# Will this change to a Trainium2 kernel pass its check?

The kernel runs 3 model parts in a row (lintf, moonenc, read2) on the 8 cores of one Trainium2 chip. It is written with Tile and Bass and kept as a source tree under src/, which a build step joins into one file. The check builds it, runs it in the instruction-level simulator with the race detector on, and compares the outputs with a reference. The source before the change passes.

## The change

~~~diff
--- a/src/moonenc/attend.py
+++ b/src/moonenc/attend.py
@@ -63,6 +63,8 @@
     a, d = moved(l, i)
     pe.wait_ge(T.eva, a)
     pe.wait_ge(T.evd, d)
+    if i == 0:
+        pe.wait_ge(T.land_v[l], 16)
     out = banks.bank(K.pairs, 6)[:, i * 52 : (i + 1) * 52]
     mm.chain(pe, out, [(M.pT[:, i % 2, t, :], M.qkvA[:, t, 104:156]) for t in range(6)]).then_inc(T.va, 1)
 def divided(K, l):
--- a/src/moonenc/plan.py
+++ b/src/moonenc/plan.py
@@ -39,6 +39,7 @@
             setattr(self, n, tc.alloc_semaphore("m_" + n))
         self.land_qkv = [tc.alloc_semaphore(f"m_land_qkv{l}", fresh=True) for l in range(2)]
         self.land_qkv0, self.land_qkv1 = self.land_qkv
+        self.land_v = [tc.alloc_semaphore(f"m_land_v{l}", fresh=True) for l in range(2)]
         self.land_mix = [tc.alloc_semaphore(f"m_land_mix{l}", fresh=True) for l in range(2)]
         self.land_mix0, self.land_mix1 = self.land_mix
         self.out_qkv0, self.out_qkv1, self.out_mix0, self.out_mix1 = (tc.alloc_semaphore(f"m_out{n}") for n in range(4))
--- a/src/moonenc/project.py
+++ b/src/moonenc/project.py
@@ -31,6 +31,9 @@
     v = banks.bank(K.pairs, 4)[: C.OWN, : C.D].rearrange("p (h e) -> p h e", e=C.E)
     act.wait_ge(T.peA, pe0 + 5)
     act.activation(M.qkv[:, :, 2, :], v, AF.Copy).then_inc(T.acA, 1)
+    out = getattr(T, f"out_qkv{l}")
+    pool.wait_ge(T.acA, ac0 + 5)
+    exchange.scatter(pool, M.qkvA[:, :, 104:], M.qkv[:, :, 2, :], T.land_v[l], out, "R (i r) S c -> S (R r) i c", r=16)
     src = qk[:, :, :, :32].rearrange("p t h (m two) -> p two t h m", two=2)
     dst = M.qkv[:, :, 0:2, :32].rearrange("p h t (m two) -> p two t h m", two=2)
     cos, sin = (K.c.turn[:, :, n, :].unsqueeze(2).to_broadcast([C.OWN, 2, 8, 16]) for n in range(2))
@@ -42,7 +45,6 @@
         dve.wait_ge(T.dvA, dv0 + 8 + 2 * n)
         dve.tensor_tensor(dst[:, n], M.tmp[:, 2 * n], M.tmp[:, 2 * n + 1], op).then_inc(T.dvA, 1)
     pool.wait_ge(T.dvA, dv0 + 12)
-    pool.wait_ge(T.acA, ac0 + 5)
-    src = M.qkv[:].rearrange("p h t e -> p h (t e)")
-    exchange.scatter(pool, M.qkvA[:], src, T.land_qkv[l], getattr(T, f"out_qkv{l}"), "R (i r) S c -> S (R r) i c", r=16)
+    src = M.qkv[:, :, 0:2, :].rearrange("p h t e -> p h (t e)")
+    exchange.scatter(pool, M.qkvA[:, :, :104], src, T.land_qkv[l], out, "R (i r) S c -> S (R r) i c", r=16)
 
--- a/src/order.py
+++ b/src/order.py
@@ -9,9 +9,9 @@
     ("lm", "land_mix", 16), ("lm", "out_mix", 16), "m.up0", "m.b_up0",
     ("lm", "land_h3", 16), ("lm", "out_h", 64), "r.tab0", "m.wq0", "m.wk0", "m.wv0",
     ("lm", "land_p3", 16), ("lm", "out_p", 64), "m.wo0", "r.tab1",
-    ("mm", "land_qkv0", 16), ("mm", "out_qkv0", 16), "m.dn0", "m.wq1", "m.wk1", "m.wv1",
+    ("mm", "land_qkv0", 16), ("mm", "out_qkv0", 32), "m.dn0", "m.wq1", "m.wk1", "m.wv1",
     ("mm", "land_mix0", 16), ("mm", "out_mix0", 16), "r.tab2", ("mm", "peC", 3), "m.wo1", ("mm", "peC", 8), "m.up1", "m.b_up1",
-    ("mm", "land_qkv1", 16), ("mm", "out_qkv1", 16), "m.dn1", "r.tab3",
+    ("mm", "land_qkv1", 16), ("mm", "out_qkv1", 32), "m.dn1", "r.tab3",
     ("mm", "land_mix1", 16), ("mm", "out_mix1", 16), "r.tab4", "r.tab5", "r.gate", "r.up", "r.wd", "r.g_m", "r.g_out",
 )
 N = {name: n for n, name in enumerate(EARLY + FIRST + OWN + tuple(x for x in REST if isinstance(x, str)))}
--- a/src/read2/combine.py
+++ b/src/read2/combine.py
@@ -27,8 +27,8 @@
 def result(K):
     pe, act, dve, pool, R, T = K.pe, K.act, K.dve, K.pool, K.r, K.rm
     pe.wait_ge(T.dvC, 6)
-    pe.wait_ge(T.land_pk, 16)
     for n in range(2):
+        pe.wait_ge(T.land_pk1 if n else T.land_pk0, 16)
         at = slice(n * C.HALF, (n + 1) * C.HALF)
         acc = banks.bank(K.pairs, n)[: C.OWN, : C.HALF]
         mm.chain(pe, acc, [(R.mixer[:], R.pkA[:, at])]).then_inc(T.peC, 1)
--- a/src/read2/mlp.py
+++ b/src/read2/mlp.py
@@ -71,12 +71,13 @@
         if n == 0:
             dve.wait_ge(T.pe, 5)
             dve.tensor_copy(R.part[:, at], acc).then_inc(T.dv, 1)
+            pool.wait_ge(T.dv, 10)
         else:
             act.wait_ge(T.pe, 6)
             act.activation(R.part[:, at], acc, AF.Copy).then_inc(T.ac, 1)
-    pool.wait_ge(T.dv, 10)
-    pool.wait_ge(T.ac, 3)
-    exchange.scatter(pool, R.ptA[:], R.part[:], T.land_pt, T.sent, "R (S r) c -> S (R r) c", r=C.OWN)
+            pool.wait_ge(T.ac, 3)
+        mark = T.land_pt1 if n else T.land_pt0
+        exchange.scatter(pool, R.ptA[:, at], R.part[:, at], mark, T.sent, "R (S r) c -> S (R r) c", r=C.OWN)
 def residual(K):
     R, z = K.r, K.pairs[0][: C.OWN, :, : C.HALF]
     pe, one, cut = K.pe, K.c.ident[: C.OWN, : C.OWN], C.WIDE - C.HALF
@@ -86,8 +87,8 @@
 def total(K):
     pe, dve, pool, R, T = K.pe, K.dve, K.pool, K.r, K.rm
     z = K.pairs[0][: C.OWN, :, : C.HALF]
-    pe.wait_ge(T.land_pt, 16)
     for n in range(2):
+        pe.wait_ge(T.land_pt1 if n else T.land_pt0, 16)
         mm.chain(pe, z[:, n, :], [(K.c.pick[:, 80 : 80 + C.OWN], R.ptA[:, n * C.HALF : (n + 1) * C.HALF])], start=False).then_inc(T.pe, 1)
     inverse_rms(K, z[:, 0, :], z[:, 1, :], 10, 1, 6)
     wait_load(K, dve, "g_out")
--- a/src/read2/plan.py
+++ b/src/read2/plan.py
@@ -49,7 +49,7 @@
         self.mixer = z.put("mixer", [P, OWN], BF)
         self.fin = z.put("fin", [OWN, D], BF)
 NAMES = ("pe", "ac", "dv", "po", "fp", "fd", "fa", "sc", "mx", "ex", "tn", "ev", "va", "acc", "peC", "acC", "dvC", "sent")
-LANDS = ("h1", "pt", "h2", "st", "pk", "fin", "y0", "y1")
+LANDS = ("h1", "pt0", "pt1", "h2", "st", "pk0", "pk1", "fin", "y0", "y1")
 class Marks:
     def __init__(self, tc):
         for n in NAMES:
--- a/src/read2/readout.py
+++ b/src/read2/readout.py
@@ -106,6 +106,9 @@
     pool, R, T = K.pool, K.r, K.rm
     pool.wait_ge(T.acc, 2 * C.GROUPS)
     exchange.scatter(pool, R.stA[:], R.stat[:], T.land_st, T.sent, "R (S r) c -> S r R c", r=C.OWN)
-    pool.wait_ge(T.acc, 2 * C.GROUPS + 2)
-    exchange.scatter(pool, R.pkA[:], R.pack[:], T.land_pk, T.sent, "R (S r) c -> S (R r) c", r=C.OWN)
+    for n in range(2):
+        at = slice(n * C.HALF, (n + 1) * C.HALF)
+        pool.wait_ge(T.acc, 2 * C.GROUPS + 1 + n)
+        mark = T.land_pk1 if n else T.land_pk0
+        exchange.scatter(pool, R.pkA[:, at], R.pack[:, at], mark, T.sent, "R (S r) c -> S (R r) c", r=C.OWN)
 
--- a/src/schedule.py
+++ b/src/schedule.py
@@ -73,9 +73,9 @@
         read2.leave(K)
         K.sp.wait_ge(K.rm.land_fin, 16)
         K.sp.sem_inc(K.gone2, 1)
-        for n in ("qkv0", "qkv1", "mix0", "mix1"):
-            K.pool.wait_ge(getattr(K.mm, "out_" + n), 16)
-        K.pool.wait_ge(K.rm.sent, 16 * 8)
+        for n, sends in (("qkv0", 2), ("qkv1", 2), ("mix0", 1), ("mix1", 1)):
+            K.pool.wait_ge(getattr(K.mm, "out_" + n), 16 * sends)
+        K.pool.wait_ge(K.rm.sent, 16 * 10)
         K.pool.sem_inc(K.end2, 1)
     nc.sync.dma_start(outs[2][:, :], K.r.finA[:])
 
~~~

## Review

The diff splits the qkv, pt and pk exchanges into two sends each and adds waits on new semaphores. This read asks how src/moonenc/project.py orders the activation, the vector work and the one send before the change, and which semaphores it counts.

~~~text
$ cat -n src/moonenc/project.py | sed -n '1,60p'
1	from src.common import banks, exchange
2	from src.common.names import AF, OP
3	from src.common.stream import RING
4	from src.moonenc import config as C
5	from src.moonenc import normed
6	from src.order import N
7	def tables(K):
8	    pool, c, M = K.pool, K.c, K.mm
9	    for n in ("cos", "sin"):
10	        pool.wait_ge(K.ring[N["m." + n] % RING], 16 * (N["m." + n] // RING + 1))
11	    pool.tensor_scalar(c.turn[:, 0], c.turn_raw[:], C.SCALE, None, OP.mult).then_inc(M.vec, 1)
12	    pool.tensor_copy(c.turn[:, 1], c.turn_raw[:]).then_inc(M.vec, 1)
13	def sums(K, l):
14	    pe, M, T = K.pe, K.m, K.mm
15	    for n, name in enumerate("qkv"):
16	        load = N[f"m.w{name}{l}"]
17	        pe.wait_ge(K.ring[load % RING], 16 * (load // RING + 1))
18	        out = banks.bank(K.pairs, 2 + n)[: C.OWN, : C.D]
19	        for b in normed.ORDER:
20	            if n == 0:
21	                normed.wait_block(K, b, T.acA, T.dvA, l * C.AC_A, l * C.DV_A)
22	            last = pe.matmul(out, M.hT[:, b, :], M.w[name][:, b, :], start=b == 0, stop=b == 3)
23	        last.then_inc(T.peA, 1)
24	def turn_by_position(K, l):
25	    act, dve, pool, M, T = K.act, K.dve, K.pool, K.m, K.mm
26	    pe0, ac0, dv0 = l * C.PE_A, l * C.AC_A, l * C.DV_A
27	    qk = K.pairs[1][: C.OWN, :, : C.D].rearrange("p t (h e) -> p t h e", e=C.E)
28	    for n in range(2):
29	        act.wait_ge(T.peA, pe0 + 3 + n)
30	        act.activation(M.qkv[:, :, n, 32:], qk[:, n, :, 32:], AF.Copy, scale=C.SCALE if n == 0 else 1.0).then_inc(T.acA, 1)
31	    v = banks.bank(K.pairs, 4)[: C.OWN, : C.D].rearrange("p (h e) -> p h e", e=C.E)
32	    act.wait_ge(T.peA, pe0 + 5)
33	    act.activation(M.qkv[:, :, 2, :], v, AF.Copy).then_inc(T.acA, 1)
34	    src = qk[:, :, :, :32].rearrange("p t h (m two) -> p two t h m", two=2)
35	    dst = M.qkv[:, :, 0:2, :32].rearrange("p h t (m two) -> p two t h m", two=2)
36	    cos, sin = (K.c.turn[:, :, n, :].unsqueeze(2).to_broadcast([C.OWN, 2, 8, 16]) for n in range(2))
37	    dve.wait_ge(T.vec, 2)
38	    dve.wait_ge(T.acA, ac0 + 4)
39	    for n, (part, table) in enumerate(((0, cos), (1, sin), (1, cos), (0, sin))):
40	        dve.tensor_tensor(M.tmp[:, n], src[:, part], table, OP.mult).then_inc(T.dvA, 1)
41	    for n, op in enumerate((OP.subtract, OP.add)):
42	        dve.wait_ge(T.dvA, dv0 + 8 + 2 * n)
43	        dve.tensor_tensor(dst[:, n], M.tmp[:, 2 * n], M.tmp[:, 2 * n + 1], op).then_inc(T.dvA, 1)
44	    pool.wait_ge(T.dvA, dv0 + 12)
45	    pool.wait_ge(T.acA, ac0 + 5)
46	    src = M.qkv[:].rearrange("p h t e -> p h (t e)")
47	    exchange.scatter(pool, M.qkvA[:], src, T.land_qkv[l], getattr(T, f"out_qkv{l}"), "R (i r) S c -> S (R r) i c", r=16)
~~~

Lines 44 to 47 of project.py show one send after dvA reaches dv0+12 and acA reaches ac0+5; the v copy on line 33 is the third acA increment of its function. This grep asks which lines define exchange.scatter and which use exchange.

~~~text
$ grep -rnE 'exchange|def scatter' src
src/schedule.py:3:from src.common import banks, exchange, stream
src/schedule.py:39:    exchange.gather(K.pool, y0[:, :, :], K.l.y[:], K.rm.land_y0, K.rm.sent, "R p f -> S R p f")
src/schedule.py:40:    exchange.gather(K.pool, y1[:, :, :], K.m.y[:], K.rm.land_y1, K.rm.sent, "R p f -> S R p f")
src/common/exchange.py:1:def scatter(pool, dst, src, recv, local, pattern, **sizes):
src/moonenc/project.py:1:from src.common import banks, exchange
src/moonenc/project.py:47:    exchange.scatter(pool, M.qkvA[:], src, T.land_qkv[l], getattr(T, f"out_qkv{l}"), "R (i r) S c -> S (R r) i c", r=16)
src/moonenc/attend.py:1:from src.common import banks, exchange, mm, softmax, warm
src/moonenc/attend.py:77:    exchange.scatter(pool, M.mixA[:], M.mix[:], T.land_mix[l], getattr(T, f"out_mix{l}"), "R (S r) i e -> S (i r) R e", r=16)
src/read2/readout.py:1:from src.common import banks, exchange, mm, softmax
src/read2/readout.py:108:    exchange.scatter(pool, R.stA[:], R.stat[:], T.land_st, T.sent, "R (S r) c -> S r R c", r=C.OWN)
src/read2/readout.py:110:    exchange.scatter(pool, R.pkA[:], R.pack[:], T.land_pk, T.sent, "R (S r) c -> S (R r) c", r=C.OWN)
src/read2/mlp.py:1:from src.common import banks, exchange, mm, norm
src/read2/mlp.py:33:    exchange.gather(pool, R.h1A[:], R.h1[:], T.land_h1, T.sent, "R r c -> S (R r) c")
src/read2/mlp.py:79:    exchange.scatter(pool, R.ptA[:], R.part[:], T.land_pt, T.sent, "R (S r) c -> S (R r) c", r=C.OWN)
src/read2/mlp.py:97:    exchange.gather(pool, R.h2A[:], R.h2[:], T.land_h2, T.sent, "R r c -> S (R r) c")
src/read2/combine.py:1:from src.common import banks, exchange, mm
src/read2/combine.py:43:    exchange.gather(pool, R.finA[:], R.fin[:], T.land_fin, T.sent, "R r c -> S (R r) c")
src/lintf/mix.py:1:from src.common import banks, exchange, mm
src/lintf/mix.py:84:    exchange.scatter(pool, L.mixA[:], L.mixT[:].rearrange("p s i r -> p s (i r)"), M.land_mix, M.out_mix, "R p S f -> S p R f")
src/lintf/mlp.py:1:from src.common import banks, exchange, mm
src/lintf/mlp.py:52:    exchange.scatter(pool, dst, src, getattr(M, f"land_p{p}"), M.out_p, "R (S r) i c -> S (R r) i c", r=16)
src/lintf/merge.py:1:from src.common import banks, exchange, mm, norm, vectors
src/lintf/merge.py:80:        exchange.gather(pool, dst, src, getattr(M, f"land_h{p}"), M.out_h, "R p f -> S p R f")
src/lintf/late.py:1:from src.common import banks, exchange, gaps, mm
src/lintf/late.py:28:    exchange.scatter(pool, L.got[:, tiles, at], L.part[:, tiles, at], mark, M.out_b, "R (S r) i c -> S (R r) i c", r=16)
src/lintf/program.py:1:from src.common import banks, exchange, warm
src/lintf/program.py:12:    exchange.credit(K.pool, K.lm.ready, K.lm.out_ready)
~~~

The grep shows scatter defined in src/common/exchange.py, with rm.sent as the local mark of the y0, y1, h1, st, pk, pt, h2 and fin sends. This read asks which matmuls in src/moonenc/attend.py read qkvA, and in what order they wait on land_qkv and other marks.

~~~text
$ cat -n src/moonenc/attend.py | sed -n '1,80p'
1	from src.common import banks, exchange, mm, softmax, warm
2	from src.common.names import AF, OP, P
3	from src.moonenc import config as C
4	def heads(K, l):
5	    pe, act, dve, M, T = K.pe, K.act, K.dve, K.m, K.mm
6	    x, pe0 = M.qkvA, l * C.PE_B
7	    pe.wait_ge(T.land_qkv[l], 16)
8	    k0, k1, q0, q1 = (banks.half(K.pairs, n)[:52] for n in (4, 5, 7, 6))
9	    for out, tiles, cols in ((k0, range(3), slice(52, 104)), (k1, range(3, 6), slice(52, 104)), (q0, range(1), slice(0, 52)), (q1, range(1, 6), slice(0, 52))):
10	        pairs = [(out[:, n * P : (n + 1) * P], x[:, i, cols]) for n, i in enumerate(tiles)]
11	        mm.turn(pe, K.c.ident, pairs).then_inc(T.peB, 1)
12	    act.wait_ge(T.peB, pe0 + 2)
13	    act.activation(M.kT[:52, 384:], k1[:, :384], AF.Copy).then_inc(T.acB, 1)
14	    for n, (dst, src) in enumerate(((M.kT[:52, :384], k0[:, :384]), (M.qT[:52, :P], q0[:, :P]), (M.qT[:52, P:], q1[:, : 5 * P]))):
15	        dve.wait_ge(T.peB, pe0 + (1, 3, 4)[n])
16	        dve.tensor_copy(dst, src).then_inc(T.dvB, 1)
17	def moved(l, i):
18	    on_act = sum(t <= i for t in C.ON_ACT)
19	    return l * len(C.ON_ACT) + on_act, l * (6 - len(C.ON_ACT)) + i + 1 - on_act
20	def scores(K, l, i):
21	    pe, M, T = K.pe, K.m, K.mm
22	    if i < 2:
23	        pe.wait_ge(T.dvB, l * C.DV_B + 2 + i)
24	        pe.wait_ge(T.acB, l * C.AC_B + 1)
25	    if i >= 2:
26	        pe.wait_ge(T.ex, 6 * l + i - 1)
27	    for n in range(2):
28	        out = K.pairs[i % 2][:, n, :384]
29	        last = pe.matmul(out, M.qT[:, i * P : (i + 1) * P], M.kT[:, n * 384 : (n + 1) * 384], start=True, stop=True)
30	    last.then_inc(T.sc, 1)
31	def row_max(K, l, i):
32	    K.dve.wait_ge(K.mm.sc, 6 * l + i + 1)
33	    softmax.minus_max(K.dve, K.m.nm[:, i : i + 1], K.pairs[i % 2][:, :, :384]).then_inc(K.mm.mx, 1)
34	def weights(K, l, i):
35	    act, M, T = K.act, K.m, K.mm
36	    act.wait_ge(T.mx, 6 * l + i + 1)
37	    if i >= 2:
38	        act.wait_ge(T.tn, 6 * l + i - 1)
39	    pr = M.pr[:, i % 2, :].rearrange("p (n k) -> p n k", n=2)
40	    softmax.exps(act, pr, K.pairs[i % 2][:, :, :384], M.nm[:, i : i + 1], M.rs[:, i : i + 1]).then_inc(T.ex, 1)
41	def turned(K, l, i):
42	    pe, T = K.pe, K.mm
43	    pe.wait_ge(T.ex, 6 * l + i + 1)
44	    if i >= 2:
45	        a, d = moved(l, i - 2)
46	        pe.wait_ge(T.eva, a)
47	        pe.wait_ge(T.evd, d)
48	    out = banks.half(K.pairs, 4 + i % 2)
49	    pr = K.m.pr[:, i % 2, :]
50	    mm.turn(pe, K.c.ident, [(out[:, t * P : (t + 1) * P], pr[:, t * P : (t + 1) * P]) for t in range(6)]).then_inc(T.tn, 1)
51	def out_of_psum(K, l, i):
52	    T, src, dst = K.mm, banks.half(K.pairs, 4 + i % 2)[:, :768], K.m.pT[:, i % 2].rearrange("p t q -> p (t q)")
53	    engine = K.act if i in C.ON_ACT else K.dve
54	    engine.wait_ge(T.tn, 6 * l + i + 1)
55	    if i >= 2:
56	        engine.wait_ge(T.va, 6 * l + i - 1)
57	    if i in C.ON_ACT:
58	        K.act.activation(dst, src, AF.Copy).then_inc(T.eva, 1)
59	    else:
60	        K.dve.tensor_copy(dst, src).then_inc(T.evd, 1)
61	def values(K, l, i):
62	    pe, M, T = K.pe, K.m, K.mm
63	    a, d = moved(l, i)
64	    pe.wait_ge(T.eva, a)
65	    pe.wait_ge(T.evd, d)
66	    out = banks.bank(K.pairs, 6)[:, i * 52 : (i + 1) * 52]
67	    mm.chain(pe, out, [(M.pT[:, i % 2, t, :], M.qkvA[:, t, 104:156]) for t in range(6)]).then_inc(T.va, 1)
68	def divided(K, l):
69	    dve, pool, M, T = K.dve, K.pool, K.m, K.mm
70	    dve.wait_ge(T.ex, 6 * l + 6)
71	    dve.reciprocal(M.rs[:], M.rs[:]).then_inc(T.dvB, 1)
72	    dve.wait_ge(T.va, 6 * l + 6)
73	    dve.wait_ge(T.dvB, l * C.DV_B + 4)
74	    out = banks.bank(K.pairs, 6)[:, :312].rearrange("p (i e) -> p i e", e=52)
75	    dve.tensor_tensor(M.mix[:], out, M.rs[:].unsqueeze(2).to_broadcast([P, 6, 52]), OP.mult).then_inc(T.dvB, 1)
76	    pool.wait_ge(T.dvB, l * C.DV_B + 5)
77	    exchange.scatter(pool, M.mixA[:], M.mix[:], T.land_mix[l], getattr(T, f"out_mix{l}"), "R (S r) i e -> S (i r) R e", r=16)
78	def run(K, l):
79	    def spin(count):
80	        warm.spin(K.pe, K.c.ident, banks.bank(K.pairs, 7), count)
~~~

attend.py lines 7 to 11 read qkvA columns 0 to 104 after land_qkv, and line 67 reads columns 104 to 156 with no other landing wait. This read asks where src/moonenc/plan.py places qkv and qkvA and what else lies there.

~~~text
$ cat -n src/moonenc/plan.py | sed -n '1,70p'
1	from src.common.arena import Zone
2	from src.common.names import BF, F32, P
3	from src.moonenc.config import D, HB, HID, KB, KP, OWN
4	class Plan:
5	    def __init__(self, nc, y):
6	        z = Zone(nc, "turnw", "m")
7	        self.w = {n: z.put("w" + n, [KP, KB, D], BF) for n in "qkvo"}
8	        self.up = z.put("up", [KP + 1, KB, HID], BF)
9	        self.dn = z.put("dn", [P, HB, D], BF)
10	        z = Zone(nc, "wo", "m")
11	        self.qkvA = z.put("qkvA", [P, 6, 156], BF, at=12288)
12	        self.mixA = z.put("mixA", [OWN, 8, 52], BF)
13	        z = Zone(nc, "keep", "m", span=21696)
14	        self.x0 = y[:, :D]
15	        self.x = z.put("x", [OWN, D], F32)
16	        self.xh = z.put("xh", [OWN, D], BF)
17	        self.hT = z.put("hT", [KP, KB, OWN], BF)
18	        self.hM = z.put("hM", [KP + 1, KB, OWN], BF)
19	        self.qkv = z.put("qkv", [OWN, 8, 3, 52], BF)
20	        self.qT = z.put("qT", [P, 768], BF)
21	        self.kT = z.put("kT", [P, 768], BF)
22	        self.tmp = z.put("tmp", [OWN, 4, 2, 8, 16], F32)
23	        z.at -= 4096
24	        self.pr = z.put("pr", [P, 2, 768], BF)
25	        self.pT = z.put("pT", [P, 2, 6, P], BF)
26	        self.mix = z.put("mix", [P, 6, 52], BF)
27	        self.mT = z.put("mT", [KP, KB, OWN], BF)
28	        self.hid = z.put("hid", [P, HB, OWN], BF)
29	        self.y = z.put("y", [OWN, D], BF)
30	        self.st = z.put("st", [OWN, 1, 6], F32)
31	        self.mv = z.put("mv", [OWN, 2], F32)
32	        self.rstd = z.put("rstd", [OWN, 1], F32)
33	        self.nm = z.put("nm", [P, 6], F32)
34	        self.rs = z.put("rs", [P, 6], F32)
35	NAMES = ("peA", "acA", "dvA", "poA", "peB", "acB", "dvB", "sc", "mx", "ex", "tn", "evd", "eva", "va", "peC", "acC", "dvC", "poC", "vec")
36	class Marks:
37	    def __init__(self, tc):
38	        for n in NAMES:
39	            setattr(self, n, tc.alloc_semaphore("m_" + n))
40	        self.land_qkv = [tc.alloc_semaphore(f"m_land_qkv{l}", fresh=True) for l in range(2)]
41	        self.land_qkv0, self.land_qkv1 = self.land_qkv
42	        self.land_mix = [tc.alloc_semaphore(f"m_land_mix{l}", fresh=True) for l in range(2)]
43	        self.land_mix0, self.land_mix1 = self.land_mix
44	        self.out_qkv0, self.out_qkv1, self.out_mix0, self.out_mix1 = (tc.alloc_semaphore(f"m_out{n}") for n in range(4))
~~~

plan.py line 11 puts qkvA at byte 12288 of zone wo and line 23 lets pr lie over tmp. The count questions stay open for the pack and part sends. This read asks which engines increment acc in src/read2/readout.py and in what order the two halves of pack are written, since the change waits for 2*GROUPS+1 and then 2*GROUPS+2.

~~~text
$ cat -n src/read2/readout.py | sed -n '50,112p'
50	    if g >= 2:
51	        pe.wait_ge(T.ev, g - 1)
52	    out = banks.half(K.pairs, 4 + g % 2)
53	    mm.turn(pe, K.c.ident, [(out[:, v * P : (v + 1) * P], R.pr[:, g % 2, v * P : (v + 1) * P]) for v in range(C.TILES)]).then_inc(T.tn, 1)
54	    act.wait_ge(T.tn, g + 1)
55	    if g >= 2:
56	        act.wait_ge(T.va, g - 1)
57	    act.activation(R.pT[:, g % 2].rearrange("p v t -> p (v t)"), out, AF.Copy).then_inc(T.ev, 1)
58	def values(K, g):
59	    pe, dve, R, T = K.pe, K.dve, K.r, K.rm
60	    total, final = R.stat[:, 1:2], g == C.GROUPS - 1
61	    out = K.pairs[0 if final else 3][:, :, : C.HALF]
62	    pe.wait_ge(T.ev, g + 1)
63	    if g and not final:
64	        pe.wait_ge(T.acc, 2 * g)
65	    for n in range(2):
66	        pairs = [(R.pT[:, g % 2, v, :], R.tab[:, g * C.TILES + v, n * C.HALF : (n + 1) * C.HALF]) for v in range(C.TILES)]
67	        last = mm.chain(pe, out[:, n, :], pairs)
68	        if n or final:
69	            last.then_inc(T.va, 1)
70	    if g == 0:
71	        dve.wait_ge(T.ex, 1)
72	        dve.tensor_copy(total, R.gs[:, 0:1]).then_inc(T.acc, 1)
73	        dve.wait_ge(T.va, 1)
74	        dve.tensor_copy(R.o[:], out).then_inc(T.acc, 1)
75	        return
76	    alpha = R.al[:, g : g + 1]
77	    dve.wait_ge(T.ex, 2 * g + 1)
78	    dve.wait_ge(T.acc, 2 * g)
79	    dve.scalar_tensor_tensor(total, total, alpha, R.gs[:, g : g + 1], OP.mult, OP.add).then_inc(T.acc, 1)
80	    if final:
81	        dve.tensor_copy(R.stat[:, 0:1], R.nm[:, g : g + 1]).then_inc(T.acc, 1)
82	        pack = R.pack[:].rearrange("p (n c) -> p n c", n=2)
83	        for n in range(2):
84	            dve.wait_ge(T.va, g + 1 + n)
85	            dve.scalar_tensor_tensor(pack[:, n], R.o[:, n], alpha, out[:, n], OP.mult, OP.add).then_inc(T.acc, 1)
86	        return
87	    dve.wait_ge(T.va, g + 1)
88	    dve.scalar_tensor_tensor(R.o[:], R.o[:], alpha, out, OP.mult, OP.add).then_inc(T.acc, 1)
89	def run(K):
90	    rows(K)
91	    for g in range(2):
92	        scores(K, g)
93	        running_max(K, g)
94	    weights(K, 0)
95	    turned(K, 0)
96	    for g in range(C.GROUPS):
97	        if g + 2 < C.GROUPS:
98	            scores(K, g + 2)
99	            running_max(K, g + 2)
100	        if g + 1 < C.GROUPS:
101	            weights(K, g + 1)
102	            turned(K, g + 1)
103	        values(K, g)
104	    send(K)
105	def send(K):
106	    pool, R, T = K.pool, K.r, K.rm
107	    pool.wait_ge(T.acc, 2 * C.GROUPS)
108	    exchange.scatter(pool, R.stA[:], R.stat[:], T.land_st, T.sent, "R (S r) c -> S r R c", r=C.OWN)
109	    pool.wait_ge(T.acc, 2 * C.GROUPS + 2)
110	    exchange.scatter(pool, R.pkA[:], R.pack[:], T.land_pk, T.sent, "R (S r) c -> S (R r) c", r=C.OWN)
~~~

readout.py lines 72 to 88 show the vector engine alone adding to acc in these lines, with pack half 0 giving 2*GROUPS+1 and half 1 giving 2*GROUPS+2, in order. This read asks how src/read2/mlp.py counts dv, ac and pe around the split of part and ptA.

~~~text
$ cat -n src/read2/mlp.py | sed -n '1,80p'
1	from src.common import banks, exchange, mm, norm
2	from src.common.names import AF, OP
3	from src.common.stream import RING
4	from src.read2 import config as C
5	from src.order import N
6	def wait_load(K, engine, name):
7	    n = N["r." + name]
8	    engine.wait_ge(K.ring[n % RING], 16 * (n // RING + 1))
9	def inverse_rms(K, first, second, dv0, po0, pe0=None):
10	    dve, pool, R, T = K.dve, K.pool, K.r, K.rm
11	    mean, var = R.mv[:, 0:1], R.mv[:, 1:2]
12	    for n, part in enumerate((first, second)):
13	        if pe0 is not None:
14	            dve.wait_ge(T.pe, pe0 + 1 + n)
15	        last = norm.moments(dve, R.st[:, n : n + 1], part, part.shape[-1])
16	    last.then_inc(T.dv, 1)
17	    dve.wait_ge(T.dv, dv0 + 1)
18	    dve.bn_aggr(R.mv[:], R.st[:]).then_inc(T.dv, 1)
19	    dve.wait_ge(T.dv, dv0 + 2)
20	    dve.scalar_tensor_tensor(R.ms[:], mean, mean, var, OP.mult, OP.add).then_inc(T.dv, 1)
21	    dve.wait_ge(T.dv, dv0 + 3)
22	    dve.tensor_scalar(R.ms[:], R.ms[:], C.EPS, None, OP.add).then_inc(T.dv, 1)
23	    pool.wait_ge(T.dv, dv0 + 4)
24	    norm.inverse(pool, R.rstd[:], R.ms[:], K.c.half[: C.OWN]).then_inc(T.po, 1)
25	    dve.wait_ge(T.po, po0 + 1)
26	def enter(K):
27	    dve, pool, R, T = K.dve, K.pool, K.r, K.rm
28	    inverse_rms(K, R.y, R.y[:, : C.EXTRA], 0, 0)
29	    wait_load(K, dve, "g_m")
30	    dve.scalar_tensor_tensor(R.h1[:, : C.WIDE], R.y, R.rstd[:], R.gain[:, 0, : C.WIDE], OP.mult, OP.mult)
31	    dve.scalar_tensor_tensor(R.h1[:, C.WIDE :], R.y[:, : C.EXTRA], R.rstd[:], R.gain[:, 0, C.WIDE :], OP.mult, OP.mult).then_inc(T.dv, 1)
32	    pool.wait_ge(T.dv, 5)
33	    exchange.gather(pool, R.h1A[:], R.h1[:], T.land_h1, T.sent, "R r c -> S (R r) c")
34	def hidden(K):
35	    pe, act, dve, R, T = K.pe, K.act, K.dve, K.r, K.rm
36	    x = R.h1A[:].rearrange("p (c b) -> p b c", b=C.KB)
37	    pe.wait_ge(T.land_h1, 16)
38	    turned = [banks.half(K.pairs, n)[: C.KP, :384] for n in range(2)]
39	    for n in range(2):
40	        mm.turn(pe, K.c.ident, [(turned[n][:, b * 128 : (b + 1) * 128], x[:, 3 * n + b, :]) for b in range(3)]).then_inc(T.pe, 1)
41	    dve.wait_ge(T.pe, 1)
42	    dve.tensor_copy(R.hT[:, 0:3, :].rearrange("p b t -> p (b t)"), turned[0]).then_inc(T.dv, 1)
43	    act.wait_ge(T.pe, 2)
44	    act.activation(R.hT[:, 3:6, :].rearrange("p b t -> p (b t)"), turned[1], AF.Copy).then_inc(T.ac, 1)
45	    for n in ("gate", "up"):
46	        wait_load(K, pe, n)
47	    pe.wait_ge(T.dv, 6)
48	    pe.wait_ge(T.ac, 1)
49	    acc = banks.bank(K.pairs, 2)
50	    mm.chain(pe, acc[:, : 2 * C.HID], [(R.hT[:, b, :], R.gu[:, b, :]) for b in range(C.KB)]).then_inc(T.pe, 1)
51	    act.wait_ge(T.pe, 3)
52	    act.activation(R.th[:], acc[:, : C.HID], AF.Tanh, scale=0.5).then_inc(T.ac, 1)
53	    dve.wait_ge(T.ac, 2)
54	    dve.scalar_tensor_tensor(R.th[:], R.th[:], 1.0, acc[:, : C.HID], OP.add, OP.mult).then_inc(T.dv, 1)
55	    dve.wait_ge(T.dv, 7)
56	    dve.scalar_tensor_tensor(R.hid[:], R.th[:], 0.5, acc[:, C.HID : 2 * C.HID], OP.mult, OP.mult).then_inc(T.dv, 1)
57	def partial(K):
58	    pe, act, dve, pool, R, T = K.pe, K.act, K.dve, K.pool, K.r, K.rm
59	    out = banks.half(K.pairs, 3)[: C.KP, :256]
60	    hid = R.hid[:].rearrange("p (c m) -> p m c", m=2)
61	    pe.wait_ge(T.dv, 8)
62	    mm.turn(pe, K.c.ident, [(out[:, m * 128 : (m + 1) * 128], hid[:, m, :]) for m in range(2)]).then_inc(T.pe, 1)
63	    dve.wait_ge(T.pe, 4)
64	    dve.tensor_copy(R.hidT[:].rearrange("p m t -> p (m t)"), out).then_inc(T.dv, 1)
65	    wait_load(K, pe, "wd")
66	    pe.wait_ge(T.dv, 9)
67	    for n in range(2):
68	        at = slice(n * C.HALF, (n + 1) * C.HALF)
69	        acc = banks.bank(K.pairs, 4 + n)[:, : C.HALF]
70	        mm.chain(pe, acc, [(R.hidT[:, m, :], R.wd[:, m, at]) for m in range(2)]).then_inc(T.pe, 1)
71	        if n == 0:
72	            dve.wait_ge(T.pe, 5)
73	            dve.tensor_copy(R.part[:, at], acc).then_inc(T.dv, 1)
74	        else:
75	            act.wait_ge(T.pe, 6)
76	            act.activation(R.part[:, at], acc, AF.Copy).then_inc(T.ac, 1)
77	    pool.wait_ge(T.dv, 10)
78	    pool.wait_ge(T.ac, 3)
79	    exchange.scatter(pool, R.ptA[:], R.part[:], T.land_pt, T.sent, "R (S r) c -> S (R r) c", r=C.OWN)
80	def residual(K):
~~~

The placement and widths of part, ptA, pack and pkA decide whether a half send can hit live bytes. This read asks where src/read2/plan.py puts them, which zones they use and how wide each is.

~~~text
$ cat -n src/read2/plan.py | sed -n '1,70p'
1	from src.common.arena import ZONES, Zone
2	from src.common.names import BF, F32, P
3	from src.read2.config import D, GROUPS, HID, KB, KP, OWN, TILES
4	class Plan:
5	    READOUT = ("stA", "pkA", "finA", "h2T", "pr", "pT", "o", "pack", "raw", "nm", "al", "gs", "stat", "cf", "cs", "small", "wide", "mixer", "fin")
6	    def __init__(self, nc, y):
7	        z = Zone(nc, "read", "r")
8	        self.gu = z.put("gu", [KP, KB, 2 * HID], BF)
9	        self.wd = z.put("wd", [KP, 2, D], BF)
10	        self.gain = z.put("gain", [OWN, 2, D], BF)
11	        self.h1A = z.put("h1A", [P, D], BF)
12	        self.ptA = z.put("ptA", [P, D], BF)
13	        self.h2A = z.put("h2A", [P, D], BF)
14	        self.stA = z.put("stA", [OWN, 8, 2], F32)
15	        self.tab = Zone(nc, "table", "r").put("tab", [P, GROUPS * TILES, D], BF)
16	        span = sum(ZONES[n][1] for n in ("mlp", "qkv", "x", "norm"))
17	        self.tabT = Zone(nc, "mlp", "r", span=span).put("tabT", [P, GROUPS, 4, 1024], BF)
18	        z = Zone(nc, "wo", "r")
19	        self.tab4 = z.put("tab4", [P, GROUPS, 512], BF)
20	        self.pkA = z.put("pkA", [P, D], BF)
21	        self.finA = z.put("finA", [P, D], BF)
22	        self.y = y[:OWN]
23	        z = Zone(nc, "turnw", "r")
24	        self.h1 = z.put("h1", [OWN, D], BF)
25	        self.hT = z.put("hT", [KP, KB, P], BF)
26	        self.th = z.put("th", [P, HID], F32)
27	        self.hid = z.put("hid", [P, HID], BF)
28	        self.hidT = z.put("hidT", [KP, 2, P], BF)
29	        self.part = z.put("part", [P, D], BF)
30	        self.h2 = z.put("h2", [OWN, D], BF)
31	        self.h2T = z.put("h2T", [P, 5, P], BF)
32	        self.pr = z.put("pr", [P, 2, 1024], BF)
33	        self.pT = z.put("pT", [P, 2, TILES, P], BF)
34	        self.o = z.put("o", [P, 2, D // 2], F32)
35	        self.pack = z.put("pack", [P, D], BF)
36	        self.st = z.put("st", [OWN, 2, 6], F32)
37	        self.mv = z.put("mv", [OWN, 2], F32)
38	        self.ms = z.put("ms", [OWN, 1], F32)
39	        self.rstd = z.put("rstd", [OWN, 1], F32)
40	        self.raw = z.put("raw", [P, 8], F32)
41	        self.nm = z.put("nm", [P, 8], F32)
42	        self.al = z.put("al", [P, 8], F32)
43	        self.gs = z.put("gs", [P, 8], F32)
44	        self.stat = z.put("stat", [P, 2], F32)
45	        self.cf = z.put("cf", [OWN, 8], F32)
46	        self.cs = z.put("cs", [OWN, 8], F32)
47	        self.small = z.put("small", [OWN, 8], F32)
48	        self.wide = z.put("wide", [OWN, 8, OWN], BF)
49	        self.mixer = z.put("mixer", [P, OWN], BF)
50	        self.fin = z.put("fin", [OWN, D], BF)
51	NAMES = ("pe", "ac", "dv", "po", "fp", "fd", "fa", "sc", "mx", "ex", "tn", "ev", "va", "acc", "peC", "acC", "dvC", "sent")
52	LANDS = ("h1", "pt", "h2", "st", "pk", "fin", "y0", "y1")
53	class Marks:
54	    def __init__(self, tc):
55	        for n in NAMES:
56	            setattr(self, n, tc.alloc_semaphore("r_" + n))
57	        for n in LANDS:
58	            setattr(self, "land_" + n, tc.alloc_semaphore("r_land_" + n, fresh=True))
~~~

The plans place tiles in zones whose byte ranges come from src/common/arena.py. This read asks at which offsets the zones start and how put advances, so that shared bytes can be worked out.

~~~text
$ cat -n src/common/arena.py | sed -n '1,40p'
1	ZONES = {}
2	BASE = 16512
3	def _lay(sizes):
4	    at = BASE
5	    for name, size in sizes:
6	        ZONES[name] = (at, size)
7	        at += size
8	_lay([("const", 6656), ("turnw", 37440), ("table", 55296), ("read", 13120),
9	      ("wo", 16384), ("mlp", 16384), ("qkv", 8192), ("x", 12288), ("norm", 12288), ("hid", 6144), ("keep", 28256)])
10	END = max(a + n for a, n in ZONES.values())
11	class Zone:
12	    def __init__(self, nc, zone, layer, span=None):
13	        self.nc, self.layer, (self.start, self.size) = nc, layer, ZONES[zone]
14	        self.size = span or self.size
15	        self.at = 0
16	    def put(self, name, shape, dtype, at=None):
17	        at = self.at if at is None else at
18	        n = 1
19	        for d in shape[1:]:
20	            n *= d
21	        n *= 4 if "32" in str(dtype) else 2
22	        assert at % 32 == 0 and at + n <= self.size, (name, at, n, self.size)
23	        self.at = at + (n + 31) // 32 * 32
24	        return self.nc.alloc_sbuf_tensor_at(f"{self.layer}_{name}", list(shape), dtype, offset=self.start + at)
~~~

plan.py and arena.py show wo as one zone shared by moonenc qkvA at 12288, moonenc mixA, and read2 tab4, pkA and finA, with ptA in zone read. Sizes give qkvA bytes 12288 to 14160 of wo and pkA 6144 to 7296, so those do not meet. This read asks how src/order.py sequences loads against land_qkv, out_qkv and the lintf marks, and which loads follow each wait.

~~~text
$ cat -n src/order.py | sed -n '1,50p'
1	EARLY = ("l.g_a", "l.b_a", "l.g_m", "l.b_m")
2	FIRST = (
3	    "l.x0", "l.x1", "l.x2", "l.x3", "l.x4", "l.x5", "l.b_q", "l.b_k", "l.wq", "l.wk", "l.wv", "l.b_v",
4	    "l.b_o", "l.wo0", "l.wo1", "l.b_mup", "l.wu", "l.wd", "l.b_mdown",
5	    "m.g_a0", "m.g_m0", "m.g_a1", "m.g_m1", "m.b_dn",
6	)
7	OWN = ("l.xo", "m.cos", "m.sin")
8	REST = (
9	    ("lm", "land_mix", 16), ("lm", "out_mix", 16), "m.up0", "m.b_up0",
10	    ("lm", "land_h3", 16), ("lm", "out_h", 64), "r.tab0", "m.wq0", "m.wk0", "m.wv0",
11	    ("lm", "land_p3", 16), ("lm", "out_p", 64), "m.wo0", "r.tab1",
12	    ("mm", "land_qkv0", 16), ("mm", "out_qkv0", 16), "m.dn0", "m.wq1", "m.wk1", "m.wv1",
13	    ("mm", "land_mix0", 16), ("mm", "out_mix0", 16), "r.tab2", ("mm", "peC", 3), "m.wo1", ("mm", "peC", 8), "m.up1", "m.b_up1",
14	    ("mm", "land_qkv1", 16), ("mm", "out_qkv1", 16), "m.dn1", "r.tab3",
15	    ("mm", "land_mix1", 16), ("mm", "out_mix1", 16), "r.tab4", "r.tab5", "r.gate", "r.up", "r.wd", "r.g_m", "r.g_out",
16	)
17	N = {name: n for n, name in enumerate(EARLY + FIRST + OWN + tuple(x for x in REST if isinstance(x, str)))}
~~~

order.py line 10 loads m.wv0 after land_h3. The occupants of zone wo in the lintf plan are still unseen. This grep asks which tiles src/lintf places in zone wo.

~~~text
$ grep -rnE 'Zone\(|\.put\(|alloc_sbuf|fresh' src/lintf
src/lintf/plan.py:6:            return Zone(nc, name, "l")
src/lintf/plan.py:7:        self.x = zone("x").put("x", [P, 6, 1024], BF)
src/lintf/plan.py:8:        self.xh = zone("hid").put("xh", [P, 3, 1024], BF)
src/lintf/plan.py:9:        self.hT = zone("norm").put("hT", [P, 8, 768], BF)
src/lintf/plan.py:11:        self.wq, self.wk, self.wv = (z.put(n, [P, 8, P], BF) for n in ("wq", "wk", "wv"))
src/lintf/plan.py:12:        self.wo = zone("wo").put("wo", [P, 8, 1024], BF)
src/lintf/plan.py:14:        self.wd = z.put("wd", [P, 4, 1024], BF)
src/lintf/plan.py:15:        self.wu = z.put("wu", [P, 8, 512], BF)
src/lintf/plan.py:16:        self.h2A = zone("x").put("h2A", [P, 6144], BF)
src/lintf/plan.py:17:        self.got = zone("norm").put("got", [P, 6, 1024], BF)
src/lintf/plan.py:18:        self.hid = zone("hid").put("hid", [P, 4, 768], BF)
src/lintf/plan.py:19:        self.part = zone("wo").put("part", [P, 6, 1024], BF)
src/lintf/plan.py:21:        self.qT = z.put("qT", [P, 768], BF)
src/lintf/plan.py:22:        self.kT = z.put("kT", [P, 768], BF)
src/lintf/plan.py:23:        self.e = z.put("e", [P, 2, 384], F32)
src/lintf/plan.py:24:        self.xh2 = z.put("xh2", [96, 1024], BF, at=3072)
src/lintf/plan.py:26:        self.ktok = z.put("ktok", [P, 5, P], BF)
src/lintf/plan.py:27:        self.va = z.put("va", [P, 6, 2, 65], BF)
src/lintf/plan.py:28:        self.A = z.put("A", [P, 2, 6, P], BF)
src/lintf/plan.py:29:        self.state = z.put("state", [P, 5, 130], BF)
src/lintf/plan.py:30:        self.mix = z.put("mix", [P, 6, P], BF)
src/lintf/plan.py:31:        self.mixT = z.put("mixT", [P, 8, 6, 16], BF)
src/lintf/plan.py:32:        self.mixA = z.put("mixA", [P, 8, 96], BF)
src/lintf/plan.py:33:        self.xo = z.put("xo", [96, 1024], BF)
src/lintf/plan.py:34:        self.h2 = z.put("h2", [P, 6, 8, 16], BF)
src/lintf/plan.py:36:        self.x2 = z.put("x2", [96, 1024], F32)
src/lintf/plan.py:37:        self.y = z.put("y", [96, 1024], BF)
src/lintf/plan.py:38:        self.st = z.put("st", [P, 2, 2, 6], F32)
src/lintf/plan.py:39:        self.mv = z.put("mv", [P, 6, 2], F32)
src/lintf/plan.py:40:        self.rstd = z.put("rstd", [P, 6], F32)
src/lintf/plan.py:41:        self.nmr = z.put("nmr", [P, 3], F32)
src/lintf/plan.py:42:        self.den = z.put("den", [P, 6, 2], F32)
src/lintf/plan.py:48:            setattr(self, n, tc.alloc_semaphore("l_" + n, fresh=n == "ready"))
src/lintf/plan.py:50:            setattr(self, "land_" + n, tc.alloc_semaphore("l_land_" + n, fresh=True))
~~~

In the changed version combine.py reads each half of pkA after the wait on that half's mark. This read asks what else src/read2/combine.py waits for before pkA.

~~~text
$ cat -n src/read2/combine.py | sed -n '1,50p'
1	from src.common import banks, exchange, mm
2	from src.common.names import AF, AX, OP, P
3	from src.read2 import config as C
4	def mixer(K):
5	    pe, act, dve, R, T = K.pe, K.act, K.dve, K.r, K.rm
6	    minus, sums = R.stA[:, :, 0], R.stA[:, :, 1]
7	    least, total = R.small[:, 0:1], R.small[:, 1:2]
8	    dve.wait_ge(T.land_st, 16)
9	    dve.tensor_reduce(least, minus, AX.X, OP.min).then_inc(T.dvC, 1)
10	    act.wait_ge(T.dvC, 1)
11	    act.activation(R.cf[:], minus, AF.Exp, scale=-1.0, bias=least).then_inc(T.acC, 1)
12	    dve.wait_ge(T.acC, 1)
13	    dve.scalar_tensor_tensor(R.cs[:], R.cf[:], 1.0, sums, OP.mult, OP.mult, accum_out=total).then_inc(T.dvC, 1)
14	    dve.wait_ge(T.dvC, 2)
15	    dve.reciprocal(total, total).then_inc(T.dvC, 1)
16	    dve.wait_ge(T.dvC, 3)
17	    dve.tensor_scalar(R.cs[:], R.cf[:], total, None, OP.mult).then_inc(T.dvC, 1)
18	    dve.wait_ge(T.dvC, 4)
19	    shape = [C.OWN, 8, C.OWN]
20	    one = K.c.ident[: C.OWN, : C.OWN]
21	    dve.tensor_tensor(R.wide[:], R.cs[:].unsqueeze(2).to_broadcast(shape), one.unsqueeze(1).to_broadcast(shape), OP.mult).then_inc(T.dvC, 1)
22	    pe.wait_ge(T.dvC, 5)
23	    out = banks.bank(K.pairs, 2)[:, : C.OWN]
24	    mm.chain(pe, out, [(R.wide[:].rearrange("p s r -> p (s r)"), one)]).then_inc(T.peC, 1)
25	    dve.wait_ge(T.peC, 1)
26	    dve.tensor_copy(R.mixer[:], out).then_inc(T.dvC, 1)
27	def result(K):
28	    pe, act, dve, pool, R, T = K.pe, K.act, K.dve, K.pool, K.r, K.rm
29	    pe.wait_ge(T.dvC, 6)
30	    pe.wait_ge(T.land_pk, 16)
31	    for n in range(2):
32	        at = slice(n * C.HALF, (n + 1) * C.HALF)
33	        acc = banks.bank(K.pairs, n)[: C.OWN, : C.HALF]
34	        mm.chain(pe, acc, [(R.mixer[:], R.pkA[:, at])]).then_inc(T.peC, 1)
35	        if n == 0:
36	            dve.wait_ge(T.peC, 2)
37	            dve.tensor_copy(R.fin[:, at], acc).then_inc(T.dvC, 1)
38	        else:
39	            act.wait_ge(T.peC, 3)
40	            act.activation(R.fin[:, at], acc, AF.Copy).then_inc(T.acC, 1)
41	    pool.wait_ge(T.dvC, 7)
42	    pool.wait_ge(T.acC, 2)
43	    exchange.gather(pool, R.finA[:], R.fin[:], T.land_fin, T.sent, "R r c -> S (R r) c")
~~~

combine.py line 29 orders the tensor engine after the vector engine's mixer work. attend.py was read to line 80; the order in which heads, turned and values are emitted on the tensor engine lies beyond. This read asks for the rest of run, to place the new wait at i equal to 0 in the engine's order.

~~~text
$ cat -n src/moonenc/attend.py | sed -n '78,110p'
78	def run(K, l):
79	    def spin(count):
80	        warm.spin(K.pe, K.c.ident, banks.bank(K.pairs, 7), count)
81	    heads(K, l)
82	    for i in range(2):
83	        scores(K, l, i)
84	        row_max(K, l, i)
85	    spin(3)
86	    for i in range(C.TILES):
87	        weights(K, l, i)
88	        if i and i - 1 in C.ON_ACT:
89	            out_of_psum(K, l, i - 1)
90	        if i + 2 < C.TILES:
91	            scores(K, l, i + 2)
92	            row_max(K, l, i + 2)
93	        turned(K, l, i)
94	        if i not in C.ON_ACT:
95	            out_of_psum(K, l, i)
96	        if i:
97	            values(K, l, i - 1)
98	        spin(1)
99	    values(K, l, C.TILES - 1)
100	    divided(K, l)
101	    K.act.preload_act_table(AF.Gelu_apprx_tanh)
~~~

The old line 45 of project.py has the same threshold on acA as the changed wait.

## Verdict

1. The change splits three sends: v from q,k; part; pack.
2. v source: project.py 33 is the third acA increment in that function; the threshold ac0+5 stays, and Pool takes this wait before the q,k send, so land_qkv still implies it. The two increments in normed.py were not read.
3. qkvA lies at 12288 to 14160 of wo (plan.py 11), also L.wo. order.py 10 loads wv0 after land_h3; that every core has then finished with L.wo is likely, not read. read2 tiles there end at 8448.
4. v readers: attend.py 67 gets the land_v wait at i=0; later values follow on PE.
5. Counts: order.py and schedule.py take 32 for two qkv sends; rm.sent rises from 8 to 10 sends, ten in the grep list with pt and pk counted twice.
6. pack: readout.py 79 to 85 are all vector increments in order, so 2*GROUPS+1 and +2 mean half 0 and half 1. combine.py 29 waits dvC before banks 0 and 1.
7. part: dv 10 is half 0 and ac 3 is half 1 (mlp.py 71 to 76). ptA has its own place in zone read.
8. Interleaved 104-byte rows: project.py 33 and 43 already write interleaved columns unordered, and attend.py 77 sends 52-element rows, so acceptance is likely. This risk weighs most and likely comes out clean.

Forecast: passes.

## The check

~~~text
tile_stack_lintf_moonenc_read2.py: 41 modules, 1686 lines
Relative error of output 0 in the simulator: 3.094e-03
Relative error of output 1 in the simulator: 3.559e-03
Relative error of output 2 in the simulator: 8.811e-03
1 passed
~~~

## What the pass rests on

The check passed with all three outputs compared, so the open risk of layout did not fire. The safety of the v split rests on the wait for land_v in attend.py before the first values matmul. Does the kernel fail when that wait alone is taken away?

The wait on land_v[l] in values at i equal to 0 is the line of the change that orders the tensor engine's reads of qkvA columns 104 to 156 after the v blocks land from the eight cores. land_qkv now counts the q,k send, which is a separate transfer; a later send's arrival likely does not order an earlier send's writes. Without the wait the tensor engine reads v bytes that no semaphore orders with the remote writes, so the race detector should raise RaceCondition on qkvA, even if the bytes have arrived in time.

~~~diff
--- a/src/moonenc/attend.py
+++ b/src/moonenc/attend.py
@@ -63,8 +63,6 @@
     a, d = moved(l, i)
     pe.wait_ge(T.eva, a)
     pe.wait_ge(T.evd, d)
-    if i == 0:
-        pe.wait_ge(T.land_v[l], 16)
     out = banks.bank(K.pairs, 6)[:, i * 52 : (i + 1) * 52]
     mm.chain(pe, out, [(M.pT[:, i % 2, t, :], M.qkvA[:, t, 104:156]) for t in range(6)]).then_inc(T.va, 1)
 def divided(K, l):
~~~

The likely result is a data race: RaceCondition from the race detector between the remote write of v into qkvA and the tensor engine's values matmul at attend.py in layer 0, rather than wrong values.

~~~text
tile_stack_lintf_moonenc_read2.py: 41 modules, 1684 lines
E   concourse.bass_interp.WorkerRaceCondition: Worker process crashed during simulation: 1 (exit code 1), 2 (exit code 1), 3 (exit code 1), 4 (exit code 1), 5 (exit code 1), 7 (exit code 1), 8 (exit code 1)
E   Worker 1 raised bass_rust.RaceCondition: Multi-core race on timed_kernel/m_qkvA_144: prior op issued by core 0, current op issued by core 0 (detected on core 0)
E   READ(timed_kernel/m_qkvA_144) without proper synchronization with prior op WRITE(timed_kernel/m_qkvA_144) that updates m_land_v0 to 2, but this READ only waited on m_land_v0 >= 0.
E   Prior Instruction I-1288 :  PL RemoteDMABroadcastHostgenTriggerAnt wait:S[m_acA]>=5 out=[dt.bfloat16@timed_kernel/m_qkvA_144_set+104:[[936, 128], [156, 6], [1, 52]]] in=[dt.bfloat16@timed_kernel/m_qkv_150_set+104:[[1248, 96], [156, 8], [1, 52]]] contiguous_bytes=104 remote_sem=183 remote_sem_name=m_land_v0 local_sem_update=SyncUpdate(sync_type='semaphore', id=187, ant_name='m_out0', update_mode='sem-add-imm', update_value=16, update_reg=None) src_stride_d=312 src_stride_i=4194304 src_stride_j=262144 dst_stride_s=4194304 dst_stride_i=312 dst_stride_j=262144 dim_i=6 dim_j=16 dst_shared=False cce=0 cce_dtype=0 replica_group_size=8 port_peer_only=False  layer=timed_kernel
E   Current Instruction I-1410 :  PE Matmult wait:S[m_evd]>=1 out=[dt.float32@pair3_set:[[1024, 128], [1, 52]]] in=[dt.bfloat16@timed_kernel/m_qkvA_144_set+104:[[936, 128], [1, 52]], dt.bfloat16@timed_kernel/m_pT_155_set:[[1536, 128], [1, 128]]] start_tensor_calc=True stop_tensor_calc=False tile_size=(128, 128) tile_position=(0, 0)  layer=timed_kernel
E   Prior WRITE AP: PhysicalAccessPattern(ap=[[936, 16], [156, 6], [1, 52]], offset=104, dtype=dt.bfloat16, dynamic_ap_info=None, memref='timed_kernel/m_qkvA_144', memsetref='timed_kernel/m_qkvA_144_set', shape_register=None, bass_ap=None)
E   Current READ AP: PhysicalAccessPattern(ap=[[936, 128], [1, 52]], offset=104, dtype=dt.bfloat16, dynamic_ap_info=None, memref='timed_kernel/m_qkvA_144', memsetref='timed_kernel/m_qkvA_144_set', shape_register=None, bass_ap=None)
E   Shadow view of prior WRITE:947
E   Shadow view of current READ:1054
E   Prior Instruction Traceback:
E     File "test_sim_stack_lintf_moonenc_read2.py", line 1161, in test_tile_stack_lintf_moonenc_read2
E       _rtest()
E     File "test_sim_stack_lintf_moonenc_read2.py", line 867, in test_tile_stack_lintf_moonenc_read2
E       _ret = tile_stack_lintf_moonenc_read2_kernel(tc, ins, outs)
E     File "src/main.py:12, in tile_stack_lintf_moonenc_read2_kernel
E       schedule__run(tc, ins, outs)
E     File "src/schedule.py:64, in schedule__run
E       moonenc_program__run(K)
E     File "src/moonenc/program.py:35, in moonenc_program__run
E       moonenc_project__turn_by_position(K, l)
E     File "src/moonenc/project.py:36, in moonenc_project__turn_by_position
E       common_exchange__scatter(pool, M.qkvA[:, :, 104:], M.qkv[:, :, 2, :], T.land_v[l], out, "R (i r) S c -> S (R r) i c", r=16)
E     File "src/common/exchange.py:2, in common_exchange__scatter
E       return pool.remote_dma_broadcast_einops(dst, src, remote_sem=recv, local_sem=local, rearrange=pattern, sizes=sizes or None)
E     File "concourse/bass.py", line 830, in remote_dma_broadcast_einops
E   Current Instruction Traceback:
E     File "test_sim_stack_lintf_moonenc_read2.py", line 1161, in test_tile_stack_lintf_moonenc_read2
E       _rtest()
E     File "test_sim_stack_lintf_moonenc_read2.py", line 867, in test_tile_stack_lintf_moonenc_read2
E       _ret = tile_stack_lintf_moonenc_read2_kernel(tc, ins, outs)
E     File "src/main.py:12, in tile_stack_lintf_moonenc_read2_kernel
E       schedule__run(tc, ins, outs)
E     File "src/schedule.py:64, in schedule__run
E       moonenc_program__run(K)
E     File "src/moonenc/program.py:45, in moonenc_program__run
E       moonenc_attend__run(K, l)
E     File "src/moonenc/attend.py:97, in moonenc_attend__run
E       moonenc_attend__values(K, l, i - 1)
E     File "src/moonenc/attend.py:67, in moonenc_attend__values
...
E     File "src/common/mm.py:4, in common_mm__chain
E       last = pe.matmul(out, lhsT, rhs, start=start and n == 0, stop=stop and n == len(pairs) - 1, skip_group_check=True)
E   caused by RuntimeError: in instruction I-1410: OpDebugInfo(OpDebugInfoData { op_name: None, tensorizer_id: None, filename: Some("tile_stack_lintf_moonenc_read2.py"), lineno: Some(348), bass_funcname: Some("common_mm__chain"), kernel_name: Some("test_tile_stack_lintf_moonenc_read2:timed_kernel"), 
E   (The other workers' errors are in this exception's `raised`, and on stderr.)
1 failed
~~~

## Why

The change sends the v columns of qkvA on their own mark, land_v, ahead of the q,k columns on land_qkv (src/moonenc/project.py). In src/moonenc/attend.py, values waits for land_v at i equal to 0 before its matmuls read columns 104 to 156. With that wait the check passed. With it removed, and the land_qkv wait in heads left in place, the race detector raised RaceCondition: on core 0 the READ of m_qkvA had waited only for m_land_v0 >= 0, while the prior WRITE updates it to 2. The runs do not isolate the splits of part and pack, or the raised counts of out_qkv and sent.

Where the check passed, the tensor engine had waited for the mark of the send that carried v before values read it; where it failed, that wait was missing.

Read before the verdict: src/moonenc/project.py:1-60, src/moonenc/attend.py:1-80, src/moonenc/plan.py:1-70, src/read2/readout.py:50-112, src/read2/mlp.py:1-80, src/read2/plan.py:1-70, src/common/arena.py:1-40, src/order.py:1-50, src/read2/combine.py:1-50, src/moonenc/attend.py:78-110.
